# Will this change to a Trainium2 kernel pass its check?

The kernel runs 3 model parts in a row (vith, minicpm2, bitnet) on the 8 cores of one Trainium2 chip. It is written with Tile and Bass and kept as a source tree under src/, which a build step joins into one file. The check builds it, runs it in the instruction-level simulator with the race detector on, and compares the outputs with a reference. The source before the change passes.

## The change

~~~diff
--- a/src/bitnet/config.py
+++ b/src/bitnet/config.py
@@ -4,14 +4,14 @@
 HEADS = KV * GROUP
 QC, KC = D // 8, KV * E // 8
 QKV = QC + 2 * KC
+HALF, COLS = 64, (128, 128, 64)
 HIDDEN, HC, TILES = 3456, 432, 4
 PAIRS = MINE * KV
 SCALE = 0.088388348
-X1 = 1536
+X1, AGAIN = 1536, 1024
 SHARDS = {
     **{f"bitnet_w_{n}": (None, EIGHT) for n in ("q", "k", "v", "o", "gate", "up", "down")},
     "bitnet_k_past": (EIGHT, None, None, None), "bitnet_v_past": (EIGHT, None, None, None),
 }
-PACKED = [("bitnet_g_a", D), ("bitnet_g_m", D)]
-COLUMNS = [("bitnet_cos", 64, 64), ("bitnet_sin", 64, 64)]
+COLUMNS = [("bitnet_cos", 64, 64), ("bitnet_sin", 64, 64), ("bitnet_g_a", D, 128)]
 
--- a/src/bitnet/mlp.py
+++ b/src/bitnet/mlp.py
@@ -5,26 +5,31 @@
 from src.common.weave_cost import SOON, pe
 def up(k):
     k.stream.need("b.wg", "b.wu")
-    nc, hT = k.nc, k.kept["b.h2T"]
+    nc, (main, halves) = k.nc, k.kept["b.h2g"]
+    tiles = [main[:, r, BATCH * m : BATCH * m + BATCH] for r in range(8) for m in range(2)] + [halves[:, BATCH * (2 * i + 1) : BATCH * (2 * i + 2)] for i in range(4)]
     gate, upper = k.bank(FAST, [128, TILES, BATCH]), k.bank(FAST, [128, TILES, BATCH])
+    t, hidT = k.sbuf("b.gated", [128, TILES, BATCH], F32), k.sbuf("b.hidT", [128, TILES, BATCH])
+    parts = ((slice(0, 128), slice(0, TILES - 1)), (slice(0, HC % 128), slice(TILES - 1, TILES)))
     for ps, w in ((gate, k.kept["b.wg"]), (upper, k.kept["b.wu"])):
         for m in range(TILES):
             lo, hi = 128 * m, min(HC, 128 * m + 128)
             for f in range(KT):
-                nc.tensor.matmul(ps[: hi - lo, m, :], w[:, f, lo:hi], hT[:, f, :], start=f == 0, stop=f == KT - 1)
+                nc.tensor.matmul(ps[: hi - lo, m, :], w[:, f, lo:hi], tiles[f], start=f == 0, stop=f == KT - 1)
+        if ps is gate:
+            for part in parts:
+                r = k.kept["b.r2"][part[0], :].unsqueeze(1).to_broadcast([part[0].stop, part[1].stop - part[1].start, BATCH])
+                nc.vector.scalar_tensor_tensor(out=t[part], in0=gate[part], scalar=0.0, in1=r, op0=ALU.max, op1=ALU.mult)
+                nc.scalar.activation(out=t[part], in_=t[part], func=ACT.Square)
+                nc.vector.tensor_tensor(out=t[part], in0=t[part], in1=r, op=ALU.mult)
         yield pe(TILES * KT, BATCH)
-    r, t, hidT = k.sbuf("b.relu", [128, TILES, BATCH], F32), k.sbuf("b.gated", [128, TILES, BATCH], F32), k.sbuf("b.hidT", [128, TILES, BATCH])
-    for rows, tiles in ((slice(0, 128), slice(0, TILES - 1)), (slice(0, HC % 128), slice(TILES - 1, TILES))):
-        part = rows, tiles
-        nc.scalar.activation(out=r[part], in_=gate[part], func=ACT.Relu)
-        nc.vector.tensor_tensor(out=t[part], in0=r[part], in1=upper[part], op=ALU.mult)
-        nc.vector.tensor_tensor(out=hidT[part], in0=t[part], in1=r[part], op=ALU.mult)
+    for part in parts:
+        nc.vector.tensor_tensor(out=hidT[part], in0=t[part], in1=upper[part], op=ALU.mult)
     [hidg] = k.traffic.receive("f", [[128, 8, TILES * BATCH]])
     k.kept["b.hidg"] = hidg
     x, full = k.traffic.piece([hidg[:, :, : (TILES - 1) * BATCH], hidg[: HC % 128, :, (TILES - 1) * BATCH :]]), (TILES - 1) * BATCH
     x.gather(hidg[:, :, :full], hidT[:, : TILES - 1, :].rearrange("p m t -> p (m t)"), "R p c -> S p R c")
     x.gather(hidg[: HC % 128, :, full:], hidT[: HC % 128, TILES - 1, :], "R p c -> S p R c")
-    x.arrive(first=True)
+    x.arrive()
 def down(k):
     k.stream.need("b.wd")
     nc, hidg, w = k.nc, k.kept["b.hidg"], k.kept["b.wd"]
--- a/src/bitnet/norm.py
+++ b/src/bitnet/norm.py
@@ -1,26 +1,63 @@
 import concourse.bass as bass
 from src.bitnet import rows
-from src.bitnet.config import BATCH, D, KT, QC, X1
-from src.common import down, owner
-from src.common.group import FAST
+from src.bitnet.config import AGAIN, BATCH, COLS, D, HALF, KT, QC, X1
+from src.common import down, owner, transpose
+from src.common.group import FAST, place
+from src.common.kit import ALU, F32
 from src.common.weave import Wait
-from src.common.weave_cost import LANDED
+from src.common.weave_cost import LANDED, pe
 from src.minicpm2.config import CFG as MINICPM
+OWN = X1 // 128
+def _tile(x, f):
+    e, c = divmod(128 * f, X1 // 8)
+    n = min(128, X1 // 8 - c)
+    at = [X1 // 8 * place(e) + c] + [X1 // 8 * place(e + 1)] * (n < 128)
+    return [x[:, a : a + n] for a in at]
 def run(k):
-    nc, got, x = k.nc, k.traffic.slots["x"], k.sbuf("b.x", [128, D])
+    got = k.traffic.slots["x"]
     yield from down.sum_shares(k, MINICPM, FAST, k.kept["m.x1f"])
     k.traffic.receive("f", [])
     e = k.traffic.piece([got[:, :X1]])
     owner.gather_rows(e, got[:, :X1], k.kept["m.yf"][:, 0, :])
     e.arrive()
     yield Wait(LANDED)
+    x, gain = got[:BATCH, :X1], k.cols["bitnet_g_a"]
+    hT = k.kept["b.h1T"] = k.sbuf("b.h1T", [128, KT, BATCH])
+    rows.turn(k, [_tile(x, f) for f in range(8)], gain, hT, [(0, "dve"), (OWN, "dve")])
+    yield pe(8, BATCH)
+    rows.turn(k, [_tile(x, f) for f in range(8, OWN)], gain, hT, [(8, "act")])
+    yield pe(4, BATCH)
+def root(k):
+    x = k.traffic.slots["x"][:BATCH, :X1]
+    by, e = x.rearrange("t (j l c) -> t j l c", j=4, l=2), X1 // 8
+    rest = AGAIN - 5 * e
+    twice = [(by[:, :, 0, :], 2.0), (x[:, e : 2 * e], 2.0), (x[:, 3 * e : 3 * e + rest], 1.0)]
+    k.kept["b.r1"] = rows.root(k, ("b.ss", "b.j"), [by[:, 1:, 1, :]], twice)
+    yield 0.0
+def residual(k):
+    nc, x, got = k.nc, k.sbuf("b.x", [128, D]), k.traffic.slots["x"]
     to, from_ = owner.eighths(x[:BATCH, :X1], False), owner.eighths(got[:BATCH, :X1], True)
     nc.vector.tensor_copy(out=to[:, :, 0, :], in_=from_[:, :, 0, :])
     nc.scalar.copy(out=to[:, :, 1, :], in_=from_[:, :, 1, :])
-    nc.vector.tensor_copy(out=x[:BATCH, X1:], in_=x[:BATCH, : D - X1])
-    hT = k.kept["b.h1T"] = k.sbuf("b.h1T", [128, KT, BATCH])
-    yield from rows.turned_norm(k, ("b.ss", "b.hn"), x[:BATCH, :], k.packed["bitnet_g_a"], hT)
-    xres = k.kept["b.xres"] = k.sbuf("b.xres", [128, QC])
+    nc.vector.tensor_copy(out=x[:BATCH, X1:], in_=x[:BATCH, :AGAIN])
+    xres = k.sbuf("b.xres", [128, QC])
     pid = nc.scalar.partition_id()
     nc.scalar.dma_start(out=xres[:BATCH, :], in_=x[:BATCH, bass.ds(pid * QC, QC)])
+    yield 0.0
+    xT, xg, gain = k.sbuf("b.xT", [128, len(COLS), BATCH]), k.sbuf("b.xg", [128, len(COLS), BATCH]), k.kept["b.gain"]
+    ps = transpose.blocks(k, FAST, [xres[:BATCH, 128 * c : 128 * c + n] for c, n in enumerate(COLS)], rows=BATCH)
+    for c, n in enumerate(COLS):
+        nc.vector.tensor_copy(out=xT[:n, c, :], in_=ps[:n, c, :])
+        nc.vector.tensor_scalar(out=xg[:n, c, :], in0=ps[:n, c, :], scalar1=gain[:n, c : c + 1], scalar2=None, op0=ALU.mult)
+    k.kept.update({"b.xT": xT, "b.xg": xg})
+    yield 0.0
+def load_gain(k):
+    nc = k.nc
+    raw, out = k.sbuf("c.gain16", [128, len(COLS)]), k.sbuf("c.gain", [128, len(COLS)], F32)
+    mine = k.ins["bitnet_g_m"][:].rearrange("(r f) -> r f", r=8)[bass.ds(nc.gpsimd.partition_id(), 1), :].squeeze(0)
+    nc.gpsimd.memset(raw[:], 0.0)
+    nc.gpsimd.dma_start(out=raw[:, 0:2], in_=mine[: 2 * 128].rearrange("(m p) -> p m", p=128))
+    nc.gpsimd.dma_start(out=raw[:HALF, 2:3], in_=mine[2 * 128 :].rearrange("(m p) -> p m", p=HALF))
+    nc.gpsimd.tensor_copy(out=out[:], in_=raw[:])
+    k.kept["b.gain"] = out
 
--- a/src/bitnet/oproj.py
+++ b/src/bitnet/oproj.py
@@ -1,31 +1,51 @@
-from src.bitnet import rows
-from src.bitnet.config import BATCH, HEADS, KT, QC
+from src.bitnet.config import BATCH, COLS, D, HALF, HEADS, KT, QC
+from src.common import norms
 from src.common.group import FAST
-from src.common.kit import ALU, F32
+from src.common.kit import ACT, ALU, F32
 from src.common.weave import Wait
 from src.common.weave_cost import SOON, pe
 def run(k):
     k.stream.need("b.wo")
-    nc, w = k.nc, k.kept["b.wo"]
+    nc, w, gain = k.nc, k.kept["b.wo"], k.kept["b.gain"]
+    xT, xg = k.kept["b.xT"], k.kept["b.xg"]
     yield Wait(SOON)
-    mixo, half = k.sbuf("b.mixo", [128, HEADS, BATCH]), HEADS // 2
-    src = k.kept["b.mixg"][:].rearrange("p r (h j) -> p r h j", h=HEADS)
-    dst = mixo[:].rearrange("p h (r j) -> p r h j", r=8)
-    nc.vector.tensor_copy(out=dst[:, :, :half, :], in_=src[:, :, :half, :])
-    nc.scalar.copy(out=dst[:, :, half:, :], in_=src[:, :, half:, :])
-    ps = k.bank(FAST, [128, QC])
-    for f in range(KT):
-        nc.tensor.matmul(ps[:BATCH, :], mixo[:, f, :], w[:, f, :], start=f == 0, stop=f == KT - 1)
-    yield pe(KT, QC)
-    x1 = k.kept["b.x1"] = k.sbuf("b.x1", [128, QC], F32)
-    nc.vector.tensor_tensor(out=x1[:BATCH, :], in0=ps[:BATCH, :], in1=k.kept["b.xres"][:BATCH, :], op=ALU.add)
-    x1h = k.sbuf("b.x1h", [128, QC])
-    nc.scalar.copy(out=x1h[:BATCH, :], in_=x1[:BATCH, :])
-    [xg] = k.traffic.receive("f", [[128, 8, QC]])
-    e = k.traffic.piece([xg])
-    e.gather(xg[:BATCH, :, :], x1h[:BATCH, :], "R t c -> S t R c")
+    mix = k.kept["b.mixg"][:].rearrange("p r (h j) -> p r h j", h=HEADS)
+    ps, h = k.bank(FAST, [128, len(COLS), BATCH]), k.sbuf("b.h2", [128, len(COLS), BATCH])
+    main, halves = k.traffic.receive("f", [[128, 8, 2 * BATCH], [128, 9 * BATCH]])
+    k.kept["b.h2g"] = main, halves
+    e = k.traffic.piece([main, halves])
+    for c, n in enumerate(COLS):
+        for f in range(KT):
+            nc.tensor.matmul(ps[:n, c, :], w[:, f, 128 * c : 128 * c + n], mix[:, :, f, :], start=f == 0, stop=f == KT - 1)
+        nc.vector.scalar_tensor_tensor(out=h[:n, c, :], in0=ps[:n, c, :], scalar=gain[:n, c : c + 1], in1=xg[:n, c, :], op0=ALU.mult, op1=ALU.add)
+        if c == 1:
+            e.gather(main[:], h[:, :2, :].rearrange("p m t -> p (m t)"), "R p c -> S p R c")
+    by = lambda half: halves[HALF * half : HALF * half + HALF, BATCH * (1 - half) : BATCH * (9 - half)].rearrange("p (r t) -> p r t", r=8)
+    for half in range(2):
+        e.gather(by(half), h[:HALF, 2, :], "R p c -> S p R c")
     e.arrive()
-    yield Wait(SOON)
-    hT = k.kept["b.h2T"] = k.sbuf("b.h2T", [128, KT, BATCH])
-    yield from rows.turned_norm(k, ("b.ss2", "b.hm"), xg[:BATCH, :, :].rearrange("t r c -> t (r c)"), k.packed["bitnet_g_m"], hT)
+    yield pe(3 * KT, BATCH)
+    x1T, sq = k.sbuf("b.x1T", [128, len(COLS), BATCH], F32), k.sbuf("b.sq", [128, len(COLS), BATCH], F32)
+    for part in ((slice(0, 128), slice(0, 2)), (slice(0, HALF), slice(2, 3))):
+        nc.vector.tensor_tensor(out=x1T[part], in0=ps[part], in1=xT[part], op=ALU.add)
+        nc.scalar.activation(out=sq[part], in_=x1T[part], func=ACT.Square)
+    total, mine = k.bank(FAST, [1, BATCH]), k.sbuf("b.ss2", [1, BATCH], F32)
+    for c, n in enumerate(COLS):
+        nc.tensor.matmul(total[:], k.ones32[:n, 0:1], sq[:n, c, :], start=c == 0, stop=c == len(COLS) - 1)
+    nc.scalar.copy(out=mine[:1, :], in_=total[:])
+    got = k.traffic.sums
+    e = k.traffic.piece([got[:8, :BATCH]])
+    e.gather(got[:8, :BATCH], mine[:1, :], "R p c -> S (R p) c")
+    e.arrive()
+    ps, x1 = k.bank(FAST, [128, QC]), k.sbuf("b.x1", [128, QC], F32)
+    for c, n in enumerate(COLS):
+        nc.tensor.transpose(ps[:BATCH, 128 * c : 128 * c + n], x1T[:n, c, :], k.ident32[:n, :n])
+    nc.scalar.copy(out=x1[:BATCH, :], in_=ps[:BATCH, :])
+    k.kept["b.x1"] = x1
+def root(k):
+    ps, r = k.bank(FAST, [128, BATCH]), k.sbuf("b.r2", [128, BATCH], F32)
+    k.nc.tensor.matmul(ps[:], k.ones32[:8, :], k.traffic.sums[:8, :BATCH], start=True, stop=True)
+    norms.rstd(k, r[:], ps[:], scale=1.0 / D)
+    k.kept["b.r2"] = r
+    yield 0.0
 
--- a/src/bitnet/plan.py
+++ b/src/bitnet/plan.py
@@ -4,15 +4,14 @@
 REGIONS = [
     ("b.kn", PAIRS * 256, ("b.keys",)), ("b.kT", PAIRS * 256, attn), ("b.v", PAIRS * 256, attn), ("b.turn", 256, attn),
     *[(f"b.w{n}", KT * c * 2, qkv) for n, c in (("q", QC), ("kv", 2 * KC))], ("b.wo", KT * QC * 2, oproj), ("b.wg", KT * HC * 2, up), ("b.wu", KT * HC * 2, up), ("b.wd", 32 * QC * 2, down),
-    ("b.x", D * 2, norm), ("b.ss", 32, norm), ("b.hn", D * 2, norm), ("b.h1T", KT * BATCH * 2, qkv),
+    ("b.x", D * 2, ("b.res",)), ("b.ss", 32, qkv), ("b.ja", D, ("b.root",)), ("b.jd", D, ("b.root",)), ("b.h1T", KT * BATCH * 2, qkv),
     ("b.qkv", QKV * 2, attn),
     ("b.raw", 30 * MINE * 2, attn), ("b.q", NQ * 2, attn), ("b.kr", KV * MINE * 4, attn), ("b.prod", NQ * 2, attn), ("b.s", NQ * 4, attn),
     ("b.sm", 32, attn), *[(f"b.p{a}", 129 * 2, attn) for a in range(2)], *[(f"b.d{a}", 256, attn) for a in range(2)],
     ("b.pT", NQ * 2, attn), ("b.pv", NQ * 4, attn), ("b.mixT", NQ * 2, oproj),
-    ("b.mixo", HEADS * BATCH * 2, oproj),
-    ("b.xres", QC * 2, oproj), ("b.x1", QC * 4, down), ("b.x1h", QC * 2, oproj),
-    ("b.ss2", 32, oproj), ("b.hm", D * 2, oproj), ("b.h2T", KT * BATCH * 2, up),
-    ("b.relu", 4 * BATCH * 4, up), ("b.gated", 4 * BATCH * 4, up), ("b.hidT", 4 * BATCH * 2, down),
+    ("b.xres", QC * 2, ("b.res",)), ("b.xT", 3 * BATCH * 2, oproj), ("b.xg", 3 * BATCH * 2, oproj), ("b.h2", 3 * BATCH * 2, up), ("b.x1T", 3 * BATCH * 4, oproj),
+    ("b.sq", 3 * BATCH * 4, oproj), ("b.ss2", BATCH * 4, up), ("b.x1", QC * 4, down), ("b.r2", BATCH * 4, up),
+    ("b.gated", 4 * BATCH * 4, up), ("b.hidT", 4 * BATCH * 2, down),
     ("b.y", QC * 2, ("end",)),
 ]
 
--- a/src/bitnet/qkv.py
+++ b/src/bitnet/qkv.py
@@ -1,5 +1,6 @@
 from src.bitnet.config import BATCH, D, KC, KT, MINE, QC, QKV
 from src.common.group import FAST
+from src.common.kit import ACT, ALU
 from src.common.weave_cost import pe
 def run(k):
     k.stream.need("b.wq", "b.wkv")
@@ -14,7 +15,9 @@
             nc.tensor.matmul(to, hT[:, f, :], w[:, f, :], start=f == 0, stop=f == KT - 1)
         at += w.shape[2]
     yield pe(KT, QKV)
-    nc.vector.tensor_copy(out=qkv[:BATCH, :], in_=ps[:BATCH, :])
+    r = k.kept["b.r1"]
+    nc.vector.tensor_scalar(out=qkv[:BATCH, :QC], in0=ps[:BATCH, :QC], scalar1=r, scalar2=None, op0=ALU.mult)
+    nc.scalar.activation(out=qkv[:BATCH, QC:], in_=ps[:BATCH, QC:], func=ACT.Copy, scale=r)
     x, at = k.traffic.piece(got), 0
     for t, n in zip(got, (QC, KC, KC)):
         x.scatter(t[:MINE, :].rearrange("j (r f) -> j r f", r=8), qkv[:BATCH, at : at + n], "R (S j) f -> S j R f")
--- a/src/bitnet/rows.py
+++ b/src/bitnet/rows.py
@@ -1,30 +1,37 @@
-from src.bitnet.config import BATCH, D, KT
-from src.common import norms, transpose
+from src.bitnet.config import BATCH, D
+from src.common import norms
 from src.common.group import FAST
-from src.common.kit import ACT, ALU, F32
-from src.common.weave import Wait
-from src.common.weave_cost import pe
-HALF = D // 2
-def turned_norm(k, names, x, gain, dst):
-    nc = k.nc
-    ss, hn = names
-    t, h = k.sbuf(ss, [128, 4], F32), k.sbuf(hn, [128, D])
-    lo, hi = slice(0, HALF), slice(HALF, D)
-    norms.square_sum(k, t[:BATCH, 0:1], x[:, lo], h[:BATCH, lo])
-    nc.vector.tensor_tensor_reduce(out=h[:BATCH, hi], in0=x[:, hi], in1=x[:, hi], scale=1.0, scalar=0.0, op0=ALU.mult, op1=ALU.add, accum_out=t[:BATCH, 1:2])
-    nc.vector.tensor_tensor(out=t[:BATCH, 2:3], in0=t[:BATCH, 0:1], in1=t[:BATCH, 1:2], op=ALU.add)
-    r = t[:BATCH, 3:4]
-    norms.rstd(k, r, t[:BATCH, 2:3], scale=1.0 / D)
-    nc.vector.tensor_scalar(out=h[:BATCH, lo], in0=x[:, lo], scalar1=r, scalar2=None, op0=ALU.mult)
-    nc.scalar.activation(out=h[:BATCH, hi], in_=x[:, hi], func=ACT.Copy, scale=r)
-    yield Wait(1.5)
-    for first, n in ((0, 8), (8, 4), (12, 8)):
-        ps = transpose.blocks(k, FAST, [h[:BATCH, f : D : KT] for f in range(first, first + n)], rows=BATCH)
-        if n == 4:
-            for f in range(first, first + n):
-                nc.scalar.activation(out=dst[:, f, :], in_=ps[:, f - first, :], func=ACT.Copy, scale=gain[:, f : f + 1])
+from src.common.kit import ACT, ALU, BF16, F32
+def turn(k, parts, gain, dst, places):
+    nc, n = k.nc, len(parts)
+    ps = k.bank(FAST, [128, n, BATCH], BF16)
+    for j, runs in enumerate(parts):
+        for i, run in enumerate(runs):
+            m = run.shape[1]
+            nc.tensor.transpose(ps[m * i : m * i + m, j, :], run, k.ident[:BATCH, :BATCH])
+    for at, engine in places:
+        if engine == "act":
+            for j in range(n):
+                nc.scalar.activation(out=dst[:, at + j, :], in_=ps[:, j, :], func=ACT.Copy, scale=gain[:, at + j : at + j + 1])
         else:
-            by = gain[:, first : first + n].unsqueeze(2).to_broadcast([128, n, BATCH])
-            nc.vector.tensor_tensor(out=dst[:, first : first + n, :], in0=ps[:], in1=by, op=ALU.mult)
-        yield pe(n, BATCH)
+            by = gain[:, at : at + n].unsqueeze(2).to_broadcast([128, n, BATCH])
+            nc.vector.tensor_tensor(out=dst[:, at : at + n, :], in0=ps[:], in1=by, op=ALU.mult)
+def root(k, names, on_act, on_dve):
+    nc, (s, junk) = k.nc, names
+    n = len(on_act) + len(on_dve)
+    t = k.sbuf(s, [128, n + 2], F32)
+    size = lambda part: part.shape[1:] if len(part.shape) > 2 else (1, part.shape[1])
+    for j, part in enumerate(on_act):
+        a, b = size(part)
+        to = k.sbuf(f"{junk}a", [128, D // 2])[:BATCH, : a * b]
+        norms.square_sum(k, t[:BATCH, j : j + 1], part, to.rearrange("t (a b) -> t a b", a=a) if len(part.shape) > 2 else to)
+    for j, (part, factor) in enumerate(on_dve, len(on_act)):
+        a, b = size(part)
+        to = k.sbuf(f"{junk}d", [128, D // 2])[:BATCH, : a * b]
+        to = to.rearrange("t (a b) -> t a b", a=a) if len(part.shape) > 2 else to
+        nc.vector.tensor_tensor_reduce(out=to, in0=part, in1=part, scale=factor, scalar=0.0, op0=ALU.mult, op1=ALU.add, accum_out=t[:BATCH, j : j + 1])
+    total, r = t[:BATCH, n : n + 1], t[:BATCH, n + 1 : n + 2]
+    nc.vector.tensor_reduce(out=total, in_=t[:BATCH, :n], axis=norms.AXIS.X, op=ALU.add)
+    norms.rstd(k, r, total, scale=1.0 / D)
+    return r
 
--- a/src/bitnet/weights.py
+++ b/src/bitnet/weights.py
@@ -1,8 +1,8 @@
 from src.common.stream import Load
 KEYS = [Load("b.kn", "keys", "bitnet_k_past", beside=("b.kT",))]
 LOADS = [
-    Load("b.wq", "packed", "bitnet_w_q"), Load("b.wkv", "packed", "bitnet_w_k", "bitnet_w_v"),
+    Load("b.wq", "natural", "bitnet_w_q"), Load("b.wkv", "natural", "bitnet_w_k", "bitnet_w_v"),
     Load("b.v", "values", "bitnet_v_past"), Load("b.wo", "natural", "bitnet_w_o"),
-    Load("b.wg", "packed", "bitnet_w_gate"), Load("b.wu", "packed", "bitnet_w_up"), Load("b.wd", "by_core", "bitnet_w_down"),
+    Load("b.wg", "paired", "bitnet_w_gate"), Load("b.wu", "paired", "bitnet_w_up"), Load("b.wd", "by_core", "bitnet_w_down"),
 ]
 
--- a/src/common/consts.py
+++ b/src/common/consts.py
@@ -22,6 +22,8 @@
     nc = k.nc
     k.ident32 = k.sbuf("c.ident32", [128, 128], F32)
     nc.vector.tensor_copy(out=k.ident32[:], in_=k.ident[:])
+    k.ones32 = k.sbuf("c.ones32", [128, 128], F32)
+    nc.vector.memset(k.ones32[:], 1.0)
     k.swap = k.sbuf("c.swap", [128, 128])
     for j in range(4):
         nc.vector.tensor_copy(out=k.swap[:, 32 * j : 32 * j + 32], in_=k.ident[:, 32 * (j ^ 1) : 32 * (j ^ 1) + 32])
--- a/src/common/exchange.py
+++ b/src/common/exchange.py
@@ -1,18 +1,21 @@
 from contextlib import contextmanager
+from src.common.kit import F32
 CHIP = [list(range(8))]
 PIECES, SENDS = 38, 28
 HELD_BACK = 9
 SLOTS = {"f": (7680, 6144), "m": (6144, 6144), "l": (3072, 3072)}
 HELD = {"x": 3072}
+SUMS = 384
 WHOLE = {"v": (512, 1280), "m": (512, 1536)}
 _BYTES = {**{f"{c}{n}": size for c, sizes in SLOTS.items() for n, size in enumerate(sizes)}, **HELD}
-REGIONS = [(f"x.{name}", size, ("end",)) for name, size in _BYTES.items()]
+REGIONS = [*[(f"x.{name}", size, ("end",)) for name, size in _BYTES.items()], ("x.sums", SUMS, ("end",))]
 class Traffic:
     def __init__(self, k):
         self.k, self.taken, self.open, self.turn = k, 0, [], dict.fromkeys(SLOTS, 1)
         self.slots = {name: k.sbuf(f"x.{name}", [128, size // 2]) for name, size in _BYTES.items()}
         self.whole = {name: k.nc.dram_tensor(f"{name}_whole", list(shape), k.bf16, addr_space="Shared") for name, shape in WHOLE.items()}
-        self.outs = [*(t[:] for t in self.slots.values()), *(t[:, :] for t in self.whole.values())]
+        self.sums = k.sbuf("x.sums", [128, SUMS // 4], F32)
+        self.outs = [*(t[:] for t in self.slots.values()), self.sums[:], *(t[:, :] for t in self.whole.values())]
     def receive(self, chain, shapes):
         self.turn[chain] = turn = 1 - self.turn[chain]
         views, at = [], 0
--- a/src/common/norms.py
+++ b/src/common/norms.py
@@ -1,4 +1,4 @@
-from src.common.kit import ACT, ALU, EXP, F32
+from src.common.kit import ACT, ALU, AXIS, EXP, F32
 def rstd(k, out, var, scale=1.0):
     k.tables(EXP)
     k.nc.scalar.activation(out=out, in_=var, func=ACT.Ln, scale=scale, bias=k.eps[: out.shape[0], :])
--- a/src/common/stream.py
+++ b/src/common/stream.py
@@ -39,13 +39,28 @@
             parts.append((t[:, at : at + full, :], src[: 128 * full, :].rearrange("(m p) c -> p m c", p=128)))
             parts.append((t[:rest, at + full : at + full + 1, :], src[128 * full :, :].unsqueeze(1)))
         return t, parts
+    def paired(self, region, name):
+        w = self.k.ins[name]
+        part = w.shape[0] // 8
+        t = self._tile(region, [128, w.shape[0] // 128, w.shape[1]])
+        parts = [(t[:, 2 * r : 2 * r + 2, :], w[part * r : part * r + 256, :].rearrange("(m p) c -> p m c", p=128)) for r in range(8)]
+        for half in range(2):
+            src = w[:, :].rearrange("(i r f) c -> r f i c", r=2, f=part)[half, 256:, :, :]
+            parts.append((t[64 * half : 64 * half + 64, 16:, :], src))
+        return t, parts
     def keys(self, region, name):
         rows = self.k.ins[name][:, :, :, :].rearrange("j h s e -> (j h s) e")
         return self._whole(region, rows.rearrange("(m p r) e -> p m (r e)", p=128, r=2))
     def values(self, region, name):
         return self._whole(region, self.k.ins[name][:, :, :, :].rearrange("j h s e -> s (j h) e"))
-    def natural(self, region, name, rows=128):
-        return self._whole(region, self.k.ins[name][:, :].rearrange("(t p) c -> p t c", p=rows))
+    def natural(self, region, *names, rows=128):
+        from_, at, parts = [self.k.ins[n] for n in names], 0, []
+        t = self._tile(region, [128, from_[0].shape[0] // rows, sum(w.shape[1] for w in from_)])
+        for w in from_:
+            n = w.shape[1]
+            parts += self._by_tiles(t[:rows, :, at : at + n], w[:, :].rearrange("(t p) c -> p t c", p=rows))
+            at += n
+        return t, parts
     def packed(self, region, *names):
         from_, at, parts = [self.k.ins[n] for n in names], 0, []
         t = self._tile(region, [128, from_[0].shape[0] // 128, sum(w.shape[1] for w in from_)])
--- a/src/schedule.py
+++ b/src/schedule.py
@@ -30,12 +30,11 @@
 SHARDS = {**v_config.SHARDS, **m_config.SHARDS, **b_config.SHARDS}
 COLUMNS = [*v_config.COLUMNS, *b_config.COLUMNS]
 OWN_ROWS = [*v_config.OWN_ROWS, *m_config.OWN_ROWS]
-PACKED = b_config.PACKED
 OWN_BYTES = 2 * sum(n // 8 for _, n in OWN_ROWS)
 ALWAYS = [("c.ident", 256), ("c.ident32", 512), ("c.ones", 256), ("c.cols", 512), ("c.eps", 32), ("c.masks", 512), ("c.swap", 256),
-          ("c.unit", 512), ("c.own", OWN_BYTES), ("c.widen", 10 * 256), ("c.packed", 4 * sum(n // 128 for _, n in PACKED))]
+          ("c.unit", 512), ("c.own", OWN_BYTES), ("c.widen", 10 * 256), ("c.ones32", 512), ("c.gain", 16)]
 LONG = ["b.turn", "m.turn", "m.q", "m.k", "m.v", *[f"v.{n}{g.tag}" for g in GROUPS for n in ("mz", "xres")], "v.qk", "v.v"]
-FIRST = [("c.cols16", 256), ("c.eighths", OWN_BYTES), ("c.spread", 256), ("c.packed16", 2 * sum(n // 128 for _, n in PACKED))]
+FIRST = [("c.cols16", 256), ("c.eighths", OWN_BYTES), ("c.spread", 256), ("c.gain16", 8)]
 REGIONS = [*[(n, b, ("end",)) for n, b in ALWAYS], *[(n, b, ("prepare",)) for n, b in FIRST], *v_plan.REGIONS, *m_plan.REGIONS, *b_plan.REGIONS, *exchange.REGIONS]
 def _start(k):
     k.packed = {}
@@ -47,7 +46,7 @@
     v_weights.load_residual(k)
     columns = consts.load_columns(k, "c.cols", COLUMNS, k.nc.gpsimd)
     m_rotation.load(k)
-    k.packed.update(consts.packed_columns(k, "c.packed", PACKED, k.nc.gpsimd))
+    b_norm.load_gain(k)
     for g in GROUPS:
         owner.blank_mix(k, v_config.CFG, g)
     m_rotation.spread(k)
@@ -84,6 +83,7 @@
 def _out(c, g):
     return f"out.{c.tag}{g.tag}", down.deliver, (c, g)
 V, M = v_config.CFG, m_config.CFG
+ROOTS = [("b.root", b_norm.root, ()), ("b.res", b_norm.residual, ()), ("b.root2", b_oproj.root, ())]
 SIDE = [("prepare", _prepare, ()), ("turns", _prepare_rotations, ()), ("b.keys", b_cache.turn, ())]
 OUTS = [_out(c, g) for c in (V, M) for g in GROUPS]
 STORES = [("to.v", down.store, (V, GROUPS, 0)), *[(f"to.m{g.tag}", down.store, (M, (g,), 1)) for g in GROUPS]]
@@ -105,17 +105,17 @@
   m.in.l m.qkv.m
 b.norm:2
   m.att.m m.qkv.l m.att.l:5
-b.norm:1 ~4 b.norm +b.v
-b.qkv
+b.norm b.root +b.v
+b.qkv b.res:1
   m.att.l +b.wo m.mid.m out.vf out.vm out.vl
 b.attn
-  m.mid.l +b.wg +b.wu +b.wd m.mlp.m:4 out.mf to.v to.mf
-b.oproj:3
-  m.mlp.m:5 m.mlp.l:7
-b.oproj b.up
-  m.mlp.m m.mlp.l m.out.m out.mm to.mm
+  m.mid.l +b.wg +b.wu +b.wd b.res m.mlp.m:4 out.mf to.v to.mf
+b.oproj
+  m.mlp.m:5 m.mlp.l:5
+b.root2 b.up
+  m.mlp.m m.mlp.l
 b.down
-  m.out.l out.ml to.b to.ml
+  m.out.m out.mm to.mm m.out.l out.ml to.b to.ml
 """
 def _chain(k, stages):
     return [(stage, partial(function, k, *args)) for stage, function, args in stages]
@@ -126,5 +126,5 @@
     with k.tc.manual_schedule(), exchange.traffic(k):
         _start(k)
         over("start")
-        follow(ORDER, [_chain(k, c) for c in (LEAD, _fill(MIDDLE), _fill(LAST), SIDE, OUTS, STORES)], over, k.stream.load, partial(warm.up, k, g=FAST))
+        follow(ORDER, [_chain(k, c) for c in (LEAD, _fill(MIDDLE), _fill(LAST), SIDE, ROOTS, OUTS, STORES)], over, k.stream.load, partial(warm.up, k, g=FAST))
 
~~~

## Review

The change drops the first=True argument of x.arrive in src/bitnet/mlp.py, adds k.traffic.sums in src/common/exchange.py and drops b.hn, b.hm and b.h2T. Who uses traffic pieces, arrive, the slot "x", HELD_BACK, PIECES and SENDS across the source?

~~~text
$ grep -rnE 'arrive\(|receive\(|slots\[|HELD_BACK|PIECES|SENDS|\.outs|traffic\.(piece|sums)' src
src/common/down.py:6:    got = k.kept[f"{c.tag}.got{g.tag}"] = k.traffic.receive(g.tag, [[128, 8, c.e]] * g.n)
src/common/down.py:19:        x = k.traffic.piece([got[n]])
src/common/down.py:21:        x.arrive()
src/common/down.py:36:    x = k.traffic.piece([rows])
src/common/down.py:39:    x.arrive()
src/common/down.py:46:            to, from_ = owner.eighths(k.outs[n][128 * g.first : 128 * g.first + g.tokens, :], False), owner.eighths(_rows(k, c, g), True)
src/common/owner.py:9:    [mixg] = k.traffic.receive(g.tag, [[128, g.n, c.e]])
src/common/owner.py:11:    x = k.traffic.piece([mixg])
src/common/owner.py:13:    x.arrive()
src/common/owner.py:36:        [k.kept[key]] = k.traffic.receive(g.tag, [[128, g.n * 8, c.kt * 16]])
src/common/owner.py:40:    x = k.traffic.piece([out])
src/common/owner.py:42:    x.arrive()
src/common/kit.py:8:        self.tc, self.nc, self.ins, self.outs = tc, tc.nc, ins, outs
src/common/exchange.py:3:PIECES, SENDS = 38, 28
src/common/exchange.py:4:HELD_BACK = 9
src/common/exchange.py:15:        self.outs = [*(t[:] for t in self.slots.values()), *(t[:, :] for t in self.whole.values())]
src/common/exchange.py:16:    def receive(self, chain, shapes):
src/common/exchange.py:23:            view = self.slots[f"{chain}{turn}"][:, at : at + n]
src/common/exchange.py:30:        one = Piece(self.k, self.handle, self.handle.sems[self.taken], self.handle.sems[PIECES + self.taken % SENDS], list(outs))
src/common/exchange.py:33:        if len(self.open) > HELD_BACK:
src/common/exchange.py:46:        self.k, self.handle, self.landed, self.sent, self.outs = k, handle, landed, sent, outs
src/common/exchange.py:55:    def arrive(self, first=False):
src/common/exchange.py:56:        self.handle.wait_inc(self.landed, self.due, acquire=self.outs, block_collective=first)
src/common/exchange.py:64:    with k.tc.collective(replica_groups=CHIP, shared_outs=k.traffic.outs, sems=PIECES + SENDS) as k.traffic.handle:
src/bitnet/norm.py:10:    nc, got, x = k.nc, k.traffic.slots["x"], k.sbuf("b.x", [128, D])
src/bitnet/norm.py:12:    k.traffic.receive("f", [])
src/bitnet/norm.py:13:    e = k.traffic.piece([got[:, :X1]])
src/bitnet/norm.py:15:    e.arrive()
src/bitnet/mlp.py:22:    [hidg] = k.traffic.receive("f", [[128, 8, TILES * BATCH]])
src/bitnet/mlp.py:24:    x, full = k.traffic.piece([hidg[:, :, : (TILES - 1) * BATCH], hidg[: HC % 128, :, (TILES - 1) * BATCH :]]), (TILES - 1) * BATCH
src/bitnet/mlp.py:27:    x.arrive(first=True)
src/bitnet/mlp.py:41:    [k.kept["b.yg"]] = [yg] = k.traffic.receive("f", [[128, 8, QC]])
src/bitnet/mlp.py:42:    x = k.traffic.piece([yg])
src/bitnet/mlp.py:44:    x.arrive()
src/bitnet/mlp.py:46:    k.nc.scalar.dma_start(out=k.outs[2][:, :], in_=k.kept["b.yg"][:BATCH, :, :].rearrange("t r c -> t (r c)"))
src/bitnet/attention.py:77:    [mixg] = k.traffic.receive("f", [[128, 8, NQ]])
src/bitnet/attention.py:79:    x = k.traffic.piece([mixg])
src/bitnet/attention.py:81:    x.arrive()
src/bitnet/qkv.py:7:    got = k.kept["b.qkvg"] = k.traffic.receive("f", [[128, D], [128, D // 4], [128, D // 4]])
src/bitnet/qkv.py:18:    x, at = k.traffic.piece(got), 0
(44 lines in all)
~~~

The grep showed that src/bitnet/mlp.py:27 is the arrive that passes first=True and that src/common/exchange.py:30 indexes semaphores by taken, PIECES and SENDS, while :33 compares the number of open pieces with HELD_BACK. How do piece, gather, arrive and close count increments, and which outputs do they acquire?

~~~text
$ cat -n src/common/exchange.py | sed -n '1,75p'
1	from contextlib import contextmanager
2	CHIP = [list(range(8))]
3	PIECES, SENDS = 38, 28
4	HELD_BACK = 9
5	SLOTS = {"f": (7680, 6144), "m": (6144, 6144), "l": (3072, 3072)}
6	HELD = {"x": 3072}
7	WHOLE = {"v": (512, 1280), "m": (512, 1536)}
8	_BYTES = {**{f"{c}{n}": size for c, sizes in SLOTS.items() for n, size in enumerate(sizes)}, **HELD}
9	REGIONS = [(f"x.{name}", size, ("end",)) for name, size in _BYTES.items()]
10	class Traffic:
11	    def __init__(self, k):
12	        self.k, self.taken, self.open, self.turn = k, 0, [], dict.fromkeys(SLOTS, 1)
13	        self.slots = {name: k.sbuf(f"x.{name}", [128, size // 2]) for name, size in _BYTES.items()}
14	        self.whole = {name: k.nc.dram_tensor(f"{name}_whole", list(shape), k.bf16, addr_space="Shared") for name, shape in WHOLE.items()}
15	        self.outs = [*(t[:] for t in self.slots.values()), *(t[:, :] for t in self.whole.values())]
16	    def receive(self, chain, shapes):
17	        self.turn[chain] = turn = 1 - self.turn[chain]
18	        views, at = [], 0
19	        for shape in shapes:
20	            n = 1
21	            for m in shape[1:]:
22	                n *= m
23	            view = self.slots[f"{chain}{turn}"][:, at : at + n]
24	            views.append(view if len(shape) == 2 else view.rearrange("p (a b) -> p a b", a=shape[1]))
25	            at += (n + 15) // 16 * 16
26	        return views
27	    def slot_of(self, view):
28	        return next(t for t in self.slots.values() if t[:].tensor.name == view.tensor.name)
29	    def piece(self, outs):
30	        one = Piece(self.k, self.handle, self.handle.sems[self.taken], self.handle.sems[PIECES + self.taken % SENDS], list(outs))
31	        self.taken += 1
32	        self.open.append(one)
33	        if len(self.open) > HELD_BACK:
34	            self.open.pop(0).settle()
35	        return one
36	    def give_back(self, regions):
37	        late = [one for one in self.open if any(one.reads(r) for r in regions)]
38	        for one in late:
39	            one.settle()
40	        self.open = [one for one in self.open if one not in late]
41	    def close(self):
42	        for one in self.open:
43	            one.settle()
44	class Piece:
45	    def __init__(self, k, handle, landed, sent, outs):
46	        self.k, self.handle, self.landed, self.sent, self.outs = k, handle, landed, sent, outs
47	        self.due, self.sources, self.each = 0, [], k.nc.gpsimd.remote_dma_broadcast_local_sem_inc
48	    def _send(self, out, in_, **word):
49	        self.due += self.handle.remote_dma_broadcast_einops(out, in_, remote_sem=self.landed, local_sem=self.sent, **word)
50	        self.sources.append(in_)
51	    def gather(self, out, in_, pattern, **sizes):
52	        self._send(out, in_, repeat=pattern, sizes=sizes or None)
53	    def scatter(self, out, in_, pattern, **sizes):
54	        self._send(out, in_, rearrange=pattern, sizes=sizes or None)
55	    def arrive(self, first=False):
56	        self.handle.wait_inc(self.landed, self.due, acquire=self.outs, block_collective=first)
57	    def settle(self):
58	        self.handle.wait_inc(self.sent, len(self.sources) * self.each, acquire_for_writing=self.sources, block_collective=True)
59	    def reads(self, region):
60	        return any(s.tensor.name.startswith(region.replace(".", "_") + "_") for s in self.sources)
61	@contextmanager
62	def traffic(k):
63	    k.traffic = Traffic(k)
64	    with k.tc.collective(replica_groups=CHIP, shared_outs=k.traffic.outs, sems=PIECES + SENDS) as k.traffic.handle:
65	        yield
66	        k.traffic.close()
~~~

The same grep did not show the order of the stages or how many pieces run. Which stages does src/schedule.py name, and in which order, given that the diff edits ORDER and adds ROOTS?

~~~text
$ cat -n src/schedule.py | sed -n '28,107p'
28	from src.vith import start as v_start
29	from src.vith import weights as v_weights
30	SHARDS = {**v_config.SHARDS, **m_config.SHARDS, **b_config.SHARDS}
31	COLUMNS = [*v_config.COLUMNS, *b_config.COLUMNS]
32	OWN_ROWS = [*v_config.OWN_ROWS, *m_config.OWN_ROWS]
33	PACKED = b_config.PACKED
34	OWN_BYTES = 2 * sum(n // 8 for _, n in OWN_ROWS)
35	ALWAYS = [("c.ident", 256), ("c.ident32", 512), ("c.ones", 256), ("c.cols", 512), ("c.eps", 32), ("c.masks", 512), ("c.swap", 256),
36	          ("c.unit", 512), ("c.own", OWN_BYTES), ("c.widen", 10 * 256), ("c.packed", 4 * sum(n // 128 for _, n in PACKED))]
37	LONG = ["b.turn", "m.turn", "m.q", "m.k", "m.v", *[f"v.{n}{g.tag}" for g in GROUPS for n in ("mz", "xres")], "v.qk", "v.v"]
38	FIRST = [("c.cols16", 256), ("c.eighths", OWN_BYTES), ("c.spread", 256), ("c.packed16", 2 * sum(n // 128 for _, n in PACKED))]
39	REGIONS = [*[(n, b, ("end",)) for n, b in ALWAYS], *[(n, b, ("prepare",)) for n, b in FIRST], *v_plan.REGIONS, *m_plan.REGIONS, *b_plan.REGIONS, *exchange.REGIONS]
40	def _start(k):
41	    k.packed = {}
42	    v_start.load(k)
43	    consts.make_first(k)
44	    warm.up(k, v_start.WARM)
45	    v_start.blank(k)
46	    own = consts.load_own_rows(k, OWN_ROWS)
47	    v_weights.load_residual(k)
48	    columns = consts.load_columns(k, "c.cols", COLUMNS, k.nc.gpsimd)
49	    m_rotation.load(k)
50	    k.packed.update(consts.packed_columns(k, "c.packed", PACKED, k.nc.gpsimd))
51	    for g in GROUPS:
52	        owner.blank_mix(k, v_config.CFG, g)
53	    m_rotation.spread(k)
54	    m_qkv.prepare(k)
55	    k.kept["widen"] = widen.prepare(k, "c.widen", v_config.D, m_config.D)
56	    consts.make_masks(k)
57	    v_start.run(k)
58	    consts.make_others(k)
59	    k.kept["prepare"] = own, columns
60	def _prepare(k):
61	    own, columns = k.kept["prepare"]
62	    k.own = consts.own_rows(k, MIDDLE, OWN_ROWS, own)
63	    v_weights.residual(k)
64	    k.cols = consts.columns(k, "c.cols", MIDDLE, *columns)
65	    yield 0.5
66	def _prepare_rotations(k):
67	    b_cache.rotation(k)
68	    m_rotation.prepare(k)
69	    yield 1.0
70	LEAD = [
71	    ("v.att.f", v_attention.run, (FAST,)), ("v.mid.f", v_mid.run, (FAST,)), ("v.mlp.f", v_mlp.run, (FAST,)),
72	    ("m.in.f", m_enter.run, (FAST,)), ("m.qkv.f", m_qkv.run, (FAST,)), ("m.att.f", m_attention.run, (FAST,)),
73	    ("m.mid.f", m_mid.run, (FAST,)), ("m.mlp.f", m_mlp.run, (FAST,)),
74	    ("b.norm", b_norm.run, ()), ("b.qkv", b_qkv.run, ()), ("b.attn", b_attention.run, ()), ("b.oproj", b_oproj.run, ()),
75	    ("b.up", b_mlp.up, ()), ("b.down", b_mlp.down, ()), ("to.b", b_mlp.store, ()),
76	]
77	def _fill(g):
78	    t, a = g.tag, (g,)
79	    return [
80	        (f"v.att.{t}", v_attention.run, a), (f"v.mid.{t}", v_mid.run, a), (f"v.mlp.{t}", v_mlp.run, a), (f"m.in.{t}", m_enter.run, a),
81	        (f"m.qkv.{t}", m_qkv.run, a), (f"m.att.{t}", m_attention.run, a), (f"m.mid.{t}", m_mid.run, a), (f"m.mlp.{t}", m_mlp.run, a),
82	        (f"m.out.{t}", m_mlp.out, a),
83	    ]
84	def _out(c, g):
85	    return f"out.{c.tag}{g.tag}", down.deliver, (c, g)
86	V, M = v_config.CFG, m_config.CFG
87	SIDE = [("prepare", _prepare, ()), ("turns", _prepare_rotations, ()), ("b.keys", b_cache.turn, ())]
88	OUTS = [_out(c, g) for c in (V, M) for g in GROUPS]
89	STORES = [("to.v", down.store, (V, GROUPS, 0)), *[(f"to.m{g.tag}", down.store, (M, (g,), 1)) for g in GROUPS]]
90	LOADS = [*v_weights.LOADS, *b_weights.KEYS, *m_weights.LOADS, *b_weights.LOADS]
91	ORDER = """
92	v.att.f:2 ~3 v.att.f:2 ~1 v.att.f:2 ~1 v.att.f
93	  v.att.m:5 v.att.l:3 v.att.m:1 prepare v.att.m:5 v.att.l:1 turns v.att.m v.att.l
94	v.mid.f:3 ~1 v.mid.f:1 ~2 v.mid.f
95	  +m.wa +m.wb +m.wv +b.kn ~4 v.mid.m:5 ~1 v.mid.m
96	v.mlp.f
97	  v.mid.l:4 ~1 v.mid.l +m.wo v.mlp.m:6
98	m.in.f
99	  b.keys +m.wg +m.wu v.mlp.m:2
100	m.qkv.f m.att.f
101	  v.mlp.m v.mlp.l:6 +m.wdown
102	m.mid.f:3 ~1 m.mid.f
103	  v.mlp.l +b.wq +b.wkv m.in.m
104	m.mlp.f
105	  m.in.l m.qkv.m
106	b.norm:2
107	  m.att.m m.qkv.l m.att.l:5
~~~

For exchange.py: landed semaphore of piece n is sems[n], sent semaphore is sems[38 + n % 28], so a piece with taken 38 would land on sems[38], the sent semaphore of pieces 0 and 28. Where does the library define wait_inc, block_collective and the collective that these calls rely on?

~~~text
$ grep -rnE 'block_collective|def wait_inc|def collective|acquire_for_writing|def remote_dma_broadcast_einops' lib/concourse
(library or docs, not printed)
~~~

The schedule lines show stages, their functions and part of their order, but not the pieces that each creates. Which stage functions call the helpers of src/common/down.py and src/common/owner.py that create pieces, so that the number of pieces before the change can be counted?

~~~text
$ grep -rnE '(down|owner)\.[a-z_]+\(|GROUPS =|FAST, MIDDLE|Group\(|yield from|def |BATCH =' src
src/main.py:6:def input_shard_spec():
src/main.py:8:def tile_stack_vith_minicpm2_bitnet_kernel(tc, ins, outs):
src/minicpm2/mlp.py:7:def run(k, g):
src/minicpm2/mlp.py:14:        gate, upper = ([(w[:, f, columns], owner.tokens(g, h, f)) for f in range(KT)] for w in ws)
src/minicpm2/mlp.py:24:    yield from down.scatter_shares(k, CFG, g, hid, k.kept["m.wdown"])
src/minicpm2/mlp.py:25:def out(k, g):
src/minicpm2/mlp.py:26:    yield from down.sum_shares(k, CFG, g, k.kept[f"m.x1{g.tag}"])
src/minicpm2/plan.py:5:def _group(g):
src/minicpm2/rotation.py:4:def load(k):
src/minicpm2/rotation.py:8:def spread(k):
src/minicpm2/rotation.py:15:def prepare(k):
src/minicpm2/enter.py:6:def run(k, g):
src/minicpm2/enter.py:7:    owner.blank_mix(k, CFG, g)
src/minicpm2/enter.py:8:    yield from down.sum_shares(k, VITH, g, k.kept[f"v.x1d{g.tag}"])
src/minicpm2/enter.py:14:    yield from norms.own_rms(k, g, "m.n1", x, k.own["minicpm2_g_a"], D, lambda t, h: owner.gather_turned(k, CFG, g, "h1", t, h))
src/minicpm2/mid.py:5:def run(k, g):
src/minicpm2/mid.py:8:    mz = owner.turned_mix(k, CFG, g)
src/minicpm2/mid.py:9:    yield from owner.output_product(k, CFG, g, mz, k.kept["m.wo"], k.kept[f"m.x{g.tag}"])
src/minicpm2/mid.py:12:    yield from norms.own_rms(k, g, "m.n2", x1, k.own["minicpm2_g_m"], D, lambda t, h: owner.gather_turned(k, CFG, g, "h2", t, h))
src/minicpm2/attention.py:7:def run(k, g):
src/minicpm2/attention.py:41:    owner.send_mix(k, CFG, g, mix)
src/minicpm2/qkv.py:6:def prepare(k):
src/minicpm2/qkv.py:15:def _rotated(k, g, t, ps):
src/minicpm2/qkv.py:29:def run(k, g):
src/minicpm2/qkv.py:37:            nc.tensor.matmul(ps[:], w[:, f, :], owner.tokens(g, h, f), start=f == 0, stop=f == KT - 1)
src/minicpm2/qkv.py:44:        nc.tensor.matmul(ps[:WIDTH, :], wv[:, f, :], owner.tokens(g, h, f), start=f == 0, stop=f == KT - 1)
src/schedule.py:40:def _start(k):
src/schedule.py:52:        owner.blank_mix(k, v_config.CFG, g)
src/schedule.py:60:def _prepare(k):
src/schedule.py:66:def _prepare_rotations(k):
src/schedule.py:77:def _fill(g):
src/schedule.py:84:def _out(c, g):
src/schedule.py:120:def _chain(k, stages):
src/schedule.py:122:def run(k):
src/schedule.py:123:    def over(stage):
src/common/down.py:5:def scatter_shares(k, c, g, hid, w):
src/common/down.py:23:def sum_shares(k, c, g, x1):
src/common/down.py:33:def deliver(k, c, g):
src/common/down.py:38:        owner.gather_rows(x, rows[128 * t : 128 * t + 128, :], y[:, t, :])
src/common/down.py:41:def store(k, c, groups, n):
(193 lines in all)
~~~

The library grep pointed to lib/concourse/tile.py lines 607 to 806 for the collective handle, its rules and wait_inc with block_collective. Which waits of an open collective are executed rather than only announced?

~~~text
$ cat -n lib/concourse/tile.py | sed -n '735,814p'
(library or docs, not printed)
~~~

The source grep was cut off at 40 of 193 lines, but showed sum_shares, scatter_shares and deliver in src/common/down.py. How many pieces does each helper create per call?

~~~text
$ cat -n src/common/down.py | sed -n '1,60p'
1	from src.common import owner
2	from src.common.kit import ALU
3	from src.common.weave import Wait
4	from src.common.weave_cost import BIG, LANDED, pe
5	def scatter_shares(k, c, g, hid, w):
6	    got = k.kept[f"{c.tag}.got{g.tag}"] = k.traffic.receive(g.tag, [[128, 8, c.e]] * g.n)
7	    for n, i in enumerate(g.tiles):
8	        part = k.sbuf(f"{c.tag}.part{i}", [128, c.d])
9	        chains = []
10	        for j in range(4):
11	            pairs = []
12	            for m in range(c.tiles):
13	                columns = w[: c.rows, m, :].rearrange("p (l j c) -> p j l c", l=2, j=4)[:, j]
14	                pairs.append((hid[: c.rows, m, 128 * n : 128 * n + 128], columns))
15	            chains.append((slice(2 * c.e * j, 2 * c.e * (j + 1)), pairs))
16	        for two in (chains[:2], chains[2:]):
17	            k.pipeline.columns(f"{c.tag}_down", two, [k.bank(g, [128, 2 * c.e]) for _ in two], part, [hid, w])
18	            yield pe(2 * c.tiles, 2 * c.e)
19	        x = k.traffic.piece([got[n]])
20	        x.scatter(got[n][:], part[:], "R (S u) (o f) -> S (o u) R f", o=8)
21	        x.arrive()
22	    yield Wait(LANDED if g.leads else BIG)
23	def sum_shares(k, c, g, x1):
24	    nc, got = k.nc, k.kept[f"{c.tag}.got{g.tag}"]
25	    y = k.kept[f"{c.tag}.y{g.tag}"] = k.sbuf(f"{c.tag}.y{g.tag}", [128, g.n, c.e])
26	    for t in range(g.n):
27	        ps = k.bank(g, [128, c.e])
28	        for r in range(8):
29	            nc.tensor.matmul(ps[:], k.ident[:], got[t][:, r, :], start=r == 0, stop=r == 7)
30	        nc.vector.scalar_tensor_tensor(out=y[:, t, :], in0=ps[:], scalar=c.branch, in1=x1[:, t, :], op0=ALU.mult, op1=ALU.add)
31	        yield pe(8, c.e)
32	    k.kept[f"{c.tag}.summed{g.tag}"] = True
33	def deliver(k, c, g):
34	    k.stream.need(f"{c.tag}.summed{g.tag}")
35	    y, rows = k.kept[f"{c.tag}.y{g.tag}"], _rows(k, c, g)
36	    x = k.traffic.piece([rows])
37	    for t in range(g.n):
38	        owner.gather_rows(x, rows[128 * t : 128 * t + 128, :], y[:, t, :])
39	    x.arrive()
40	    yield 0.0
41	def store(k, c, groups, n):
42	    if "pid" not in k.kept:
43	        k.kept["pid"] = k.nc.sync.partition_id()
44	    with k.tc.If(k.kept["pid"] == 0):
45	        for g in groups:
46	            to, from_ = owner.eighths(k.outs[n][128 * g.first : 128 * g.first + g.tokens, :], False), owner.eighths(_rows(k, c, g), True)
47	            for l in range(2):
48	                k.nc.sync.dma_start(out=to[:, :, l, :], in_=from_[:, :, l, :])
49	    yield 0.0
50	def _rows(k, c, g):
51	    return k.traffic.whole[c.tag][128 * g.first : 128 * g.first + g.tokens, :]
~~~

The same grep showed gather_turned, turned_mix, output_product and send_mix in src/common/owner.py. How many pieces does each create, and what does owner.eighths say of the place of each eighth in slot "x"?

~~~text
$ cat -n src/common/owner.py | sed -n '1,75p'
1	from src.common.kit import ALU, F32
2	from src.common.weave_cost import pe
3	def blank_mix(k, c, g):
4	    t = k.kept[f"{c.tag}.mz{g.tag}"] = k.sbuf(f"{c.tag}.mz{g.tag}", [128, c.kt, g.n, 48])
5	    k.nc.gpsimd.memset(t[:], 0.0)
6	def turn(k, c, out, rows):
7	    k.nc.vector.transpose(out=out.rearrange("p (l b) u -> p b l u", l=2), in_=rows.rearrange("p (e b) -> p b e", b=c.nb))
8	def send_mix(k, c, g, mix):
9	    [mixg] = k.traffic.receive(g.tag, [[128, g.n, c.e]])
10	    k.kept[f"{c.tag}.mixg{g.tag}"] = mixg
11	    x = k.traffic.piece([mixg])
12	    x.scatter(mixg[:], mix[:], "R (S u) i f -> S (R u) i f")
13	    x.arrive()
14	def turned_mix(k, c, g):
15	    mz, mixg = k.kept[f"{c.tag}.mz{g.tag}"], k.kept[f"{c.tag}.mixg{g.tag}"]
16	    for t in range(g.n):
17	        turn(k, c, mz[:, :, t, 16:32], mixg[:, t, :])
18	    return mz
19	def output_product(k, c, g, mz, w, residual, sums=None):
20	    nc = k.nc
21	    x1 = k.kept[f"{c.tag}.x1{g.tag}"] = k.sbuf(f"{c.tag}.x1{g.tag}", [128, g.n, c.e], F32)
22	    for t in range(g.n):
23	        ps = k.bank(g, [128, c.e])
24	        for f in range(c.kt):
25	            for half in range(2):
26	                for j in range(4):
27	                    at = c.e * (4 * half + j)
28	                    first, last = f == half == 0, f == c.kt - 1 and half == 1
29	                    nc.tensor.matmul(ps[32 * j : 32 * j + 32, :], mz[:, f, t, 16 - 16 * half : 48 - 16 * half], w[:, f, at : at + c.e], start=first, stop=last)
30	        kw = {} if sums is None else {"accum_out": sums[:, t : t + 1]}
31	        nc.vector.scalar_tensor_tensor(out=x1[:, t, :], in0=ps[:], scalar=c.branch, in1=residual[:, t, :], op0=ALU.mult, op1=ALU.add, **kw)
32	        yield pe(8 * c.kt, 40)
33	def gather_turned(k, c, g, name, t, h):
34	    key = f"{c.tag}.{name}g{g.tag}"
35	    if t == 0:
36	        [k.kept[key]] = k.traffic.receive(g.tag, [[128, g.n * 8, c.kt * 16]])
37	    hT = k.sbuf(f"{c.tag}.{name}T{g.tag}{t}", [128, c.kt, 16])
38	    turn(k, c, hT[:], h)
39	    out = k.kept[key][:, 8 * t : 8 * t + 8, :]
40	    x = k.traffic.piece([out])
41	    x.gather(out, hT[:].rearrange("p f u -> p (f u)"), "R p c -> S p R c")
42	    x.arrive()
43	def tokens(g, gathered, f):
44	    return gathered[:, :, 16 * f : 16 * f + 16]
45	def gather_rows(x, out, rows):
46	    x.gather(out, rows, "R (o u) f -> S (R u) (o f)", o=8)
47	def eighths(rows, in_place_order):
48	    return rows.rearrange("t (j l c) -> t j l c" if in_place_order else "t (l j c) -> t j l c", j=4, l=2)
~~~

src/common/down.py gives one piece per tile in scatter_shares (19) and one per deliver (36); src/common/owner.py gives one per send_mix (11) and one per gather_turned call (40); owner.eighths puts eighth 4l+j at place 2j+l. By tile.py, a wait_inc on one of the block's own slots without block_collective executes nothing itself. How often do callers invoke these, and what are the tile counts of the groups?

~~~text
$ grep -rnE 'send_mix\(|gather_turned\(|own_rms\(|scatter_shares\(|GROUPS|LAST\b.*=|MIDDLE\b.*=|FAST\b.*=|then\(|send\(t|def own_rms|Group\(|def place|MINE.*=' src
src/minicpm2/config.py:5:MINE = 3
src/minicpm2/mlp.py:24:    yield from down.scatter_shares(k, CFG, g, hid, k.kept["m.wdown"])
src/minicpm2/plan.py:1:from src.common.group import GROUPS
src/minicpm2/plan.py:4:ALL = lambda s: tuple(f"{s}.{g.tag}" for g in GROUPS)
src/minicpm2/plan.py:27:    *[r for g in GROUPS for r in _group(g)],
src/minicpm2/enter.py:14:    yield from norms.own_rms(k, g, "m.n1", x, k.own["minicpm2_g_a"], D, lambda t, h: owner.gather_turned(k, CFG, g, "h1", t, h))
src/minicpm2/mid.py:12:    yield from norms.own_rms(k, g, "m.n2", x1, k.own["minicpm2_g_m"], D, lambda t, h: owner.gather_turned(k, CFG, g, "h2", t, h))
src/minicpm2/attention.py:2:from src.common.group import GROUPS
src/minicpm2/attention.py:9:    k.stream.need(*(f"m.kv{o.tag}" for o in GROUPS if o.first <= g.first))
src/minicpm2/attention.py:30:                nc.tensor.matmul(ps[:], k.ident[:], k.masks[:, 1:2, :].to_broadcast([128, MINE, 128]), start=False, stop=True)
src/minicpm2/attention.py:41:    owner.send_mix(k, CFG, g, mix)
src/minicpm2/qkv.py:27:        two = [x[rows, :] if head == MINE else x[rows, :].rearrange("p (i t) -> p i t", t=128) for x in (a, b)]
src/schedule.py:12:from src.common.group import FAST, GROUPS, LAST, MIDDLE
src/schedule.py:37:LONG = ["b.turn", "m.turn", "m.q", "m.k", "m.v", *[f"v.{n}{g.tag}" for g in GROUPS for n in ("mz", "xres")], "v.qk", "v.v"]
src/schedule.py:51:    for g in GROUPS:
src/schedule.py:88:OUTS = [_out(c, g) for c in (V, M) for g in GROUPS]
src/schedule.py:89:STORES = [("to.v", down.store, (V, GROUPS, 0)), *[(f"to.m{g.tag}", down.store, (M, (g,), 1)) for g in GROUPS]]
src/schedule.py:129:        follow(ORDER, [_chain(k, c) for c in (LEAD, _fill(MIDDLE), _fill(LAST), SIDE, OUTS, STORES)], over, k.stream.load, partial(warm.up, k, g=FAST))
src/common/down.py:5:def scatter_shares(k, c, g, hid, w):
src/common/owner.py:8:def send_mix(k, c, g, mix):
src/common/owner.py:33:def gather_turned(k, c, g, name, t, h):
src/common/norms.py:19:def own_rms(k, g, name, x, gain, d, send):
src/common/norms.py:32:        send(t, h[:, t, :])
src/common/norms.py:52:        send(t, h[:, t, :])
src/common/group.py:4:def place(eighth):
src/common/group.py:23:ALL = Group("a", (0, 1, 2, 3), (0, 1, 2, 3, 4, 5, 6, 7))
src/common/group.py:24:FAST = Group("f", (0,), (0, 1, 2))
src/common/group.py:25:MIDDLE = Group("m", (1, 2), (3, 4, 5))
src/common/group.py:26:LAST = Group("l", (3,), (6, 7))
src/common/group.py:27:GROUPS = (FAST, MIDDLE, LAST)
src/vith/config.py:5:MINE = HEADS // 8
src/vith/start.py:14:        k.stream.send(t, [(t[:], src)])
src/vith/mlp.py:19:    yield from down.scatter_shares(k, CFG, g, hid, k.kept["v.wdown"])
src/vith/plan.py:1:from src.common.group import GROUPS
src/vith/plan.py:4:ALL = lambda s: tuple(f"{s}.{g.tag}" for g in GROUPS)
src/vith/plan.py:27:    *[r for g in GROUPS for r in _group(g)],
src/vith/mid.py:15:    send = lambda t, h: owner.gather_turned(k, CFG, g, "h2", t, h)
src/vith/attention.py:14:            nc.tensor.matmul(ps[:], qk[:, h, 128 * i : 128 * i + 128], qk[:, MINE + h, :], start=True, stop=True)
src/vith/attention.py:29:                nc.tensor.matmul(ps[:, s, :], qk[:, MINE + h, keys], qk[:, h, lo:hi], start=True, stop=True)
src/vith/attention.py:42:    owner.send_mix(k, CFG, g, mix)
(50 lines in all)
~~~

src/common/exchange.py:30 would give the last piece, if there are 39, sems[38] as its remote_sem while that slot also serves as local_sem. Which checks in lib/concourse concern a slot that holds both local and remote increments?

~~~text
$ grep -rnE 'local_sem=.{0,60}(remote|peers|also|both|same)|both .{0,30}(local_sem|remote_sem)|(remote_sem|slot).{0,60}(must not|may not|cannot|must differ|never).{0,40}|_refuse_a_slot|def _not_settled' lib/concourse/tile.py
(library or docs, not printed)
~~~

Calls times groups or tiles: send_mix 2*3, gather_turned 3*4, scatter_shares 2*4, deliver 6, bitnet 6 make 38, so the sums piece makes 39 and the last lands on sems[38]. Piece 28 is likely the gather of m.mid.l. Does give_back settle that piece early, when its h2T region ends?

~~~text
$ grep -rnE 'give_back|h2T|def over|over\(|def follow|def need|_group\(g\):|self\.ends|\.over\b|regions' src
src/minicpm2/plan.py:5:def _group(g):
src/minicpm2/plan.py:16:        *[(f"m.h2T{t}{i}", KT * 32, (f"out.m{t}",)) for i in range(n)],
src/schedule.py:123:    def over(stage):
src/schedule.py:124:        k.arena.over(stage, k.traffic.give_back)
src/schedule.py:128:        over("start")
src/common/arena.py:5:    def __init__(self, pool, regions):
src/common/arena.py:8:        self.size = {name: (size + 31) // 32 * 32 for name, size, _ in regions}
src/common/arena.py:9:        self.open = {name: {*last} for name, _, last in regions}
src/common/arena.py:10:        assert len(self.size) == len(regions), "a region is listed twice"
src/common/arena.py:22:    def reserve(self, regions, top=False):
src/common/arena.py:23:        for r in sorted(regions, key=lambda r: -self.size[r]) if top else regions:
src/common/arena.py:35:    def over(self, stage, before):
src/common/stream.py:6:        self.region, self.kind, self.args, self.more, self.regions = region, kind, args, more, (region, *beside)
src/common/stream.py:13:        self.k.arena.reserve(x.regions, top=True)
src/common/stream.py:16:    def need(self, *keys):
src/common/weave.py:6:        self.stages, self.over, self.steps = list(stages), over, None
src/common/weave.py:18:        self.over(self.stages.pop(0)[0])
src/common/weave.py:19:def follow(order, chains, over, load, warm):
src/common/exchange.py:36:    def give_back(self, regions):
src/common/exchange.py:37:        late = [one for one in self.open if any(one.reads(r) for r in regions)]
src/vith/plan.py:5:def _group(g):
src/vith/plan.py:14:        *[(f"v.h2T{t}{i}", KT * 32, (f"m.in.{t}",)) for i in range(n)], (f"v.hid{t}", MT * n * 256, mlp),
src/build.py:175:    def needs(a, b, seen):  # whether loading a needs b loaded first
src/bitnet/mlp.py:8:    nc, hT = k.nc, k.kept["b.h2T"]
src/bitnet/plan.py:14:    ("b.ss2", 32, oproj), ("b.hm", D * 2, oproj), ("b.h2T", KT * BATCH * 2, up),
src/bitnet/oproj.py:29:    hT = k.kept["b.h2T"] = k.sbuf("b.h2T", [128, KT, BATCH])
~~~

src/minicpm2/plan.py:16 keeps m.h2T of group l until out.ml ends, so give_back does not settle a gather of m.mid.l before the last piece. The remaining question is whether the library refuses a slot used as local_sem by one piece and remote_sem by another, or the simulator reports it. Which lines in lib/concourse speak of it?

~~~text
$ grep -rnE '[Ss]emaphore race|as (a |its )?local_sem.{0,40}remote|local_sem (is|and|==|in).{0,40}remote_sem|remote_sem (is|and|==|in).{0,40}local_sem|(mix|both).{0,40}(local|own) (sends|increments|completions)|slot.{0,50}(both|mixed|mixes)|two hands|in one count' lib/concourse
(library or docs, not printed)
~~~

No refusal of a shared slot appeared, though lib/concourse/tile.py:667 asks that a slot carry either completions or arrivals. The sums piece raises the total from 38 to 39, past PIECES. Does the check report that two kinds of increment can meet one wait on sems[38]?

## Verdict

1. The change adds the sums piece to src/bitnet/oproj.py; exchange.py:3 stays at PIECES 38, SENDS 28.
2. Pieces before: send_mix 2*3 (owner.py:11), gather_turned 3*4 (owner.py:40), scatter_shares 2*4 (down.py:19), deliver 6 (down.py:36), bitnet 6: 38, so arrivals used sems[0] to sems[37], one each. Now there are 39.
3. By exchange.py:30 the last piece, likely out.ml, lands on sems[38]. That is also the sent slot of pieces 0 and 28 (38 + 28 % 28). tile.py:667 wants a slot for one kind only.
4. Piece 28 is likely the gather of m.mid.l. Its source region lasts until out.ml (minicpm2/plan.py:16), so give_back does not settle it early; exchange.py:33 settles it at the earliest when piece 37 is made. A peer's out.ml needs this core's m.mlp.l shares, sent before that, but not this settle. The completion of piece 28 can meet the wait for arrivals. This likely fires and weighs most.
5. Eighth places (owner.py:48 against the doubled parts of root), the paired weight rows and the 9-block halves agree in index. Slot f still alternates, and each send follows its receipts by data.
6. Open: the dropped first=True at mlp.py:27, arena space, PSUM banks, c.cols width, and a refusal by the build of the doubly used slot; each weighs less.

Forecast: semaphore race.

## The check

~~~text
tile_stack_vith_minicpm2_bitnet.py: 45 modules, 1681 lines
E   concourse.bass_interp.WorkerRaceCondition: Worker process crashed during simulation: 1 (exit code 1)
E   Worker 1 raised bass_rust.SemaphoreRace: SP (I-9142) waits for semaphore $152 collective_38_88 >= 48, which can be met by Pool (I-3586) (incremented it to 32), core 0 (I-4502) (incremented it to 36), core 7 (I-4502) (incremented it to 40), core 4 (I-4502) (incremented it to 44), core 1 (I-4502) (incremented it to 48) and also by Pool (I-3586) (incremented it to 32), core 0 (I-4502) (incremented it to 36), core 7 (I-4502) (incremented it to 40), core 4 (I-4502) (incremented it to 44), core 1 (I-4502) (incremented it to 48), core 5 (I-4502) (incremented it to 52), core 3 (I-4502) (incremented it to 56), core 6 (I-4502) (incremented it to 60): on hardware the wait may pass after either.
1 failed
~~~

## Finding the cause

The check answered that yes, two kinds of increment can meet a wait: SP waits for 48 on collective_38_88, whose count goes 32 by Pool and then up in steps of 4 by cores. With PIECES at 39 the last piece would have an arrival slot of its own. Does check.log show the line of I-9142, I-3586 or I-4502?

~~~text
$ grep -rnE 'I-9142|I-3586|I-4502|[Ss]emaphore|collective_38|exchange\.py|oproj\.py|down\.py' check.log
29:bass_rust.SemaphoreRace: SP (I-9142) waits for semaphore $152 collective_38_88 >= 48, which can be met by Pool (I-3586) (incremented it to 32), core 0 (I-4502) (incremented it to 36), core 7 (I-4502) (incremented it to 40), core 4 (I-4502) (incremented it to 44), core 1 (I-4502) (incremented it to 48) and also by Po
44:E   Worker 1 raised bass_rust.SemaphoreRace: SP (I-9142) waits for semaphore $152 collective_38_88 >= 48, which can be met by Pool (I-3586) (incremented it to 32), core 0 (I-4502) (incremented it to 36), core 7 (I-4502) (incremented it to 40), core 4 (I-4502) (incremented it to 44), core 1 (I-4502) (incremented it t
~~~

The earlier library grep pointed to collective_fits and collective_slots_wanted at lib/concourse/tile.py:2027 and 2110. Raising PIECES alone makes 39 + 28 = 67 semaphores. Which limit does lib/concourse/tile.py set on the slots of one collective?

~~~text
$ grep -rnE 'sems.{0,50}(at most|limit|fits|max|leaves|spare|too many|free)|(at most|limit|max|free|spare).{0,40}(sems|semaphores|slots)|MAX_.*SEM|NUM_.*SEM' lib/concourse/tile.py
(library or docs, not printed)
~~~

check.log:29 repeats the race without source lines. lib/concourse/tile.py:2042 bounds a collective by NUM_COLLECTIVE_SEM_LANES, with a ring that grows on demand. Which value does that constant have, and what do the stubs say of it?

~~~text
$ grep -rnE 'NUM_COLLECTIVE_SEM_LANES|collective_sem_count.{0,60}=' lib/concourse
(library or docs, not printed)
~~~

lib/concourse/tile.py:667 was found to ask for one kind of increment per slot. Which further rules around it bear on reusing a sent slot?

~~~text
$ cat -n lib/concourse/tile.py | sed -n '640,700p'
(library or docs, not printed)
~~~

The fix must keep every semaphore within the limit that the library sets. Which lines of lib/concourse/tile.py around 2027 to 2060 tell whether 67 slots can be obtained?

~~~text
$ cat -n lib/concourse/tile.py | sed -n '2027,2075p'
(library or docs, not printed)
~~~

lib/concourse/tile.py:2042 leaves the limit to a constant kept in Rust, whose value its stub at tile_scheduler_rust.pyi:33 does not show, and tile.py:653 asks, for a local_sem= slot, that nothing more be sent on it after a wait_inc on that slot which Pool does not execute. Do the docs give the number of semaphore slots that a collective may take?

~~~text
$ grep -rnE '[0-9]+ (collective )?(slots|sems|lanes|semaphores)|sems=[0-9]+|collective_sem' docs
(library or docs, not printed)
~~~

Do other library lines name the figure, for instance as a lane count of 66, 67 or 72?

~~~text
$ grep -rnE '(64|66|67|68|72|80|88|96|128) (collective|slots|sems|semaphore|lanes|lane)|(sems|lanes|slots).{0,20}(64|66|67|68|72|80|88|96|128)\b' lib/concourse
(library or docs, not printed)
~~~

Neither the docs nor lib/concourse gave the lane limit, so it stays open. The counts of src/common/exchange.py:3 and :30 decide the race. With an arrival slot for the 39th piece and SENDS kept at 28, does the kernel build and pass?

The message names collective_38, a wait of SP for 48, 32 reached by Pool and further increments of 4 from cores, core 0 (worker 1 itself) among them. The change adds the sums piece in src/bitnet/oproj.py (the second k.traffic.piece), which raises the pieces from 38 to 39, while src/common/exchange.py keeps PIECES at 38. In Traffic.piece the piece with taken 38 therefore takes sems[38] for arrivals. The same handle is sems[PIECES + taken % SENDS] for pieces 0 and 28, whose completions likely add 16 each and make the 32. The wait for 48 is likely 16 for settled piece 0 plus 32 for the arrivals of the last piece, with piece 28 not yet settled. The completion of piece 28 then stands in for four arrivals of 4, so the wait can pass early. lib/concourse/tile.py:667 asks for separate slots.

~~~diff
--- a/src/common/exchange.py
+++ b/src/common/exchange.py
@@ -1,7 +1,7 @@
 from contextlib import contextmanager
 from src.common.kit import F32
 CHIP = [list(range(8))]
-PIECES, SENDS = 38, 28
+PIECES, SENDS = 39, 28
 HELD_BACK = 9
 SLOTS = {"f": (7680, 6144), "m": (6144, 6144), "l": (3072, 3072)}
 HELD = {"x": 3072}
~~~

The last piece gets its own arrival slot, and the completion slots start at sems[39], so this semaphore race should go away. The kernel likely passes. The main risk is that 67 semaphores exceed the lane limit, which the build would refuse.

~~~text
tile_stack_vith_minicpm2_bitnet.py: 45 modules, 1681 lines
Relative error of output 0 in the simulator: 3.727e-03
Relative error of output 1 in the simulator: 4.155e-03
Relative error of output 2 in the simulator: 7.010e-03
1 passed
~~~

## Why

The new piece for k.traffic.sums in src/bitnet/oproj.py raised the pieces from 38 to 39, while src/common/exchange.py:3 kept PIECES at 38. By line 30, the piece with taken 38 then took sems[38] for its arrivals, the handle that pieces 0 and 28 use for their completed sends. The run ended in SemaphoreRace: on collective_38, a wait of SP for 48 could be met after Pool's increment to 32 and increments of 4 by cores 0, 7, 4 and 1, or after those and three more, by cores 5, 3 and 6. With PIECES at 39 as the only edit, the check passed, which bears out the shared slot as the cause. In these runs, 38 pieces with PIECES 38 and 39 pieces with PIECES 39 passed, and 39 pieces with PIECES 38 raced.

Read before the verdict: src/common/exchange.py:1-75, src/schedule.py:28-107, lib/concourse/tile.py:735-814, src/common/down.py:1-60, src/common/owner.py:1-75.
